# Will this change to a Trainium2 kernel pass its check?

The kernel runs 3 model parts in a row (nemotron, olmoe, olmo) on the 8 cores of one Trainium2 chip. It is written with Tile and Bass and kept as a source tree under src/, which a build step joins into one file. The check builds it, runs it in the instruction-level simulator with the race detector on, and compares the outputs with a reference. The source before the change passes.

## The change

~~~diff
--- a/src/olmoe/overflow.py
+++ b/src/olmoe/overflow.py
@@ -28,7 +28,7 @@
     in_banks(L, "over", hT[:], 4, columns, F32, times_gain(L, L.gm, 4))
     gate, own = tile([T, XC], F32, "over_gate"), slice(XC * TEAM, None)
     nc.vector.scalar_tensor_tensor(
-        out=gate[:], in0=L.slot[:, own], scalar=float(CAP), in1=L.gates[:, own], op0=ALU.is_ge, op1=ALU.mult
+        out=gate[:], in0=L.slot[:, own], scalar=8.0, in1=L.gates[:, own], op0=ALU.is_ge, op1=ALU.mult
     )
     times(nc, gate[:], gate[:], L.rstd2[:])
     return hT, gate
--- a/src/olmoe/prepare.py
+++ b/src/olmoe/prepare.py
@@ -29,6 +29,7 @@
     nc.gpsimd.iota(
         L.iota[:], pattern=[[1, CAP]], base=0, channel_multiplier=0, allow_small_or_imprecise_dtypes=True
     )
+    nc.gpsimd.memset(L.iota[:, 8:], 1000.0)
     L.causal = const([128, 128], F32, "causal")
     fill_causal(nc, L.causal, [[-1, 128]], NEG)
     L.rowsel = const([128, TR, STEP], BF16, "rowsel")
~~~

## Review

The change replaces CAP by 8.0 in overflow.py's gate and fills columns 8 and up of L.iota with 1000.0 in prepare.py. The first question is where CAP and iota are defined and read across src/.

~~~text
$ grep -rnE '\bCAP\b|iota' src
src/olmoe/down.py:3:from src.olmoe.config import CAP, DT, T, TEAM, XC, XT
src/olmoe/down.py:33:    rows, dn = slice(0, CAP * (XC - 1)), dns[r % 2]
src/olmoe/down.py:41:    nc, s, tile = L.nc, slice(CAP * (XC - 1), CAP * XC), L.sb.last.tile
src/olmoe/down.py:56:    s = slice(CAP * x, CAP * (x + 1))
src/olmoe/down.py:58:        ps[s, :], lhsT=L.hid_all[:, r, 128 * i + CAP * x : 128 * i + CAP * (x + 1)],
src/olmoe/experts.py:6:from src.olmoe.config import CAP, D, DT, F, T, TEAM, XC
src/olmoe/experts.py:27:    L.hT = [L.sb.early.tile([128, 4, XC * CAP], BF16, f"hT{n}") for n in range(4)]
src/olmoe/experts.py:51:            s, split = slice(CAP * e, CAP * (e + 1)), n == 1 and e == XC - 1
src/olmoe/experts.py:65:    most, last = slice(0, CAP * (XC - 1)), slice(CAP * (XC - 1), CAP * XC)
src/olmoe/routing.py:4:from src.olmoe.config import CAP, T, TEAM, X, XC, XT
src/olmoe/routing.py:23:    take = L.take_all = work([T, n, CAP], BF16, "take")
src/olmoe/routing.py:25:        out=take[:], in0=bcast_mid(slot[:], CAP), in1=bcast_lead(L.iota[:], n), op=ALU.is_equal
src/olmoe/routing.py:27:    L.take = const([T, XC * CAP], BF16, "take_own")
src/olmoe/routing.py:28:    L.take_f = const([T, XC * CAP], F32, "take_f")
src/olmoe/routing.py:60:        p = slice(e * CAP, (e + 1) * CAP)
src/olmoe/config.py:14:CAP = 32
src/olmoe/overflow.py:5:from src.olmoe.config import CAP, F, KT, T, TEAM, XC
src/olmoe/overflow.py:17:    with L.tc.If(L.counts[XC] > CAP):
src/olmoe/overflow.py:22:            with L.tc.If(L.counts[e] > CAP):
src/olmoe/overflow.py:31:        out=gate[:], in0=L.slot[:, own], scalar=float(CAP), in1=L.gates[:, own], op0=ALU.is_ge, op1=ALU.mult
src/olmoe/overflow.py:50:    with L.tc.If(counts[XC] > CAP) as over:
src/olmoe/overflow.py:52:            with L.tc.If(counts[e] > CAP):
src/olmoe/prepare.py:5:from src.olmoe.config import CAP, DC, EPS, KT, NEG, STEP, TR
src/olmoe/prepare.py:28:    L.iota = const([128, CAP], F32, "iota")
src/olmoe/prepare.py:29:    nc.gpsimd.iota(
src/olmoe/prepare.py:30:        L.iota[:], pattern=[[1, CAP]], base=0, channel_multiplier=0, allow_small_or_imprecise_dtypes=True
~~~

CAP is 32 in config.py line 14; L.iota is written in prepare.py lines 28-30 and read in routing.py line 25; overflow.py branches on counts above CAP. This read asks how slot, take and counts are formed in routing.py.

~~~text
$ cat -n src/olmoe/routing.py | sed -n '1,80p'
1	from concourse import mybir
2	from src.common.base import ALU, AXIS, BF16, F32, bcast_lead, bcast_mid
3	from src.common.pe import by_dve, in_banks, spread_rows, transposed
4	from src.olmoe.config import CAP, T, TEAM, X, XC, XT
5	def spread_gates(L):
6	    nc = L.nc
7	    ps = L.ps("gates", [T, X])
8	    spread_rows(nc, ps[:], L.rows["gates"][:].rearrange("a (j x) -> a j x", j=8), L.spread)
9	    every = L.sb.work.tile([T, X], F32, "gates_all")
10	    nc.vector.tensor_copy(out=every[:], in_=ps[:])
11	    L.gates = L.sb.const.tile([T, XT + XC], F32, "gates")
12	    nc.scalar.copy(out=L.gates[:, 0:XT], in_=L.own.part_of_team(every, XT, TEAM))
13	    nc.scalar.copy(out=L.gates[:, XT:], in_=L.own.part(every, XC))
14	def assign_slots(L):
15	    nc, n, work, const = L.nc, XT + XC, L.sb.work.tile, L.sb.const.tile
16	    mask = work([T, n], BF16, "mask")
17	    nc.vector.tensor_scalar(out=mask[:], in0=L.gates[:], scalar1=0.0, scalar2=None, op0=ALU.not_equal)
18	    ps = L.ps("slot", [T, n])
19	    nc.tensor.matmul(ps[:], lhsT=L.before[:], rhs=mask[:], start=True, stop=True)
20	    slot = L.slot = const([T, n], F32, "slot")
21	    nc.vector.scalar_tensor_tensor(out=slot[:], in0=ps[:], scalar=1.0, in1=mask[:], op0=ALU.add, op1=ALU.mult)
22	    nc.vector.tensor_scalar(out=slot[:], in0=slot[:], scalar1=-1.0, scalar2=None, op0=ALU.add)
23	    take = L.take_all = work([T, n, CAP], BF16, "take")
24	    nc.vector.tensor_tensor(
25	        out=take[:], in0=bcast_mid(slot[:], CAP), in1=bcast_lead(L.iota[:], n), op=ALU.is_equal
26	    )
27	    L.take = const([T, XC * CAP], BF16, "take_own")
28	    L.take_f = const([T, XC * CAP], F32, "take_f")
29	    for out in (L.take, L.take_f):
30	        nc.vector.tensor_copy(out=out[:], in_=take[:, XT:].rearrange("p x s -> p (x s)"))
31	def slots_on_partitions(L):
32	    L.put = L.sb.const.tile([128, TEAM, T], BF16, "put")
33	    flat = L.take_all[:].rearrange("p x s -> p (x s)")
34	    blocks = [flat[:, r * 128 : (r + 1) * 128] for r in range(TEAM)]
35	    in_banks(L, "put", L.put[:], TEAM, transposed(L, blocks), BF16, by_dve(L))
36	def count_tokens(L):
37	    nc, gates, work = L.nc, L.rows["gates"], L.sb.work.tile
38	    mask = work([16, 8 * X], BF16, "count_mask")
39	    nc.vector.tensor_scalar(out=mask[:], in0=gates[:], scalar1=0.0, scalar2=None, op0=ALU.not_equal)
40	    ps = L.ps("count", [1, 8 * X])
41	    nc.tensor.matmul(ps[:], lhsT=L.c.ones[0:16, 0:1], rhs=mask[:], start=True, stop=True)
42	    count = work([1, X], F32, "count")
43	    nc.vector.tensor_reduce(
44	        out=count[:], in_=ps[:].rearrange("o (j x) -> o x j", j=8), axis=AXIS.X, op=ALU.add
45	    )
46	    L.top_count = L.sb.const.tile([1, XC + 1], mybir.dt.int32, "top_count")
47	    by_place = count[:].rearrange("o (r e) -> o e r", e=XC)
48	    nc.vector.tensor_reduce(out=L.top_count[:, 0:XC], in_=by_place, axis=AXIS.X, op=ALU.max)
49	    nc.vector.tensor_reduce(out=L.top_count[:, XC:], in_=count[:], axis=AXIS.X, op=ALU.max)
50	def slot_scales(L):
51	    nc, const = L.nc, L.sb.const.tile
52	    cols = const([T, XC + 1], F32, "slot_cols")
53	    nc.vector.tensor_copy(out=cols[:, 0:XC], in_=L.gates[:, XT:])
54	    nc.vector.tensor_copy(out=cols[:, XC : XC + 1], in_=L.rstd2[:])
55	    ps = L.ps("scales", [128, XC + 1])
56	    nc.tensor.matmul(ps[:], lhsT=L.take_f[:], rhs=cols[:], start=True, stop=True)
57	    L.r_slot, L.gr_slot = (const([128, 1], F32, name) for name in ("r_slot", "gr_slot"))
58	    nc.vector.tensor_copy(out=L.r_slot[:], in_=ps[:, XC : XC + 1])
59	    for e in range(XC):
60	        p = slice(e * CAP, (e + 1) * CAP)
61	        nc.vector.tensor_tensor(out=L.gr_slot[p], in0=ps[p, e : e + 1], in1=L.r_slot[p], op=ALU.mult)
~~~

CAP is 32 in config.py line 14, and the guards in overflow.py lines 17, 22, 50 and 52 keep CAP. This read asks what the overflow path does with the gate and when it runs.

~~~text
$ cat -n src/olmoe/overflow.py | sed -n '1,80p'
1	from src.common.activations import gated, silu
2	from src.common.base import ALU, BF16, ENG, F32
3	from src.common.norms import times
4	from src.common.pe import accumulate, by_dve, in_banks, times_gain, transposed
5	from src.olmoe.config import CAP, F, KT, T, TEAM, XC
6	from src.olmoe.experts import feature_columns
7	ALL = (ENG.Pool, ENG.Activation, ENG.PE, ENG.DVE, ENG.SP)
8	TRANSFERS = XC
9	def make_room(L):
10	    areas = (L.sb.over_team_01, L.sb.over_team_01, L.sb.over_team_2, L.sb.over_team_3)
11	    L.over_team = [area.tile([128, TEAM, 4 * T], BF16, f"over_team{e}") for e, area in enumerate(areas)]
12	    return L.over_team
13	def load_counts(L, engines=ALL):
14	    count = lambda e: L.nc.values_load(L.top_count[0:1, e : e + 1], engines=engines, min_val=0, max_val=T)
15	    return [count(e) for e in range(XC + 1)]
16	def hidden_overflow(L):
17	    with L.tc.If(L.counts[XC] > CAP):
18	        hT, gate = tokens_without_slot(L)
19	        tile = L.sb.over_work.tile
20	        work = tile([T, F], F32, "over_act"), tile([T, F], BF16, "over_hid"), tile([128, 4, T], BF16, "over_hidT")
21	        for e, team in enumerate(L.over_team):
22	            with L.tc.If(L.counts[e] > CAP):
23	                one_expert(L, e, hT, gate[:, e : e + 1], team, work)
24	def tokens_without_slot(L):
25	    nc, tile = L.nc, L.sb.over.tile
26	    hT = tile([128, KT, T], BF16, "over_hT")
27	    columns = lambda ps, k: accumulate(nc, ps, [(feature_columns(L, k), L.c.ident[:])])
28	    in_banks(L, "over", hT[:], 4, columns, F32, times_gain(L, L.gm, 4))
29	    gate, own = tile([T, XC], F32, "over_gate"), slice(XC * TEAM, None)
30	    nc.vector.scalar_tensor_tensor(
31	        out=gate[:], in0=L.slot[:, own], scalar=float(CAP), in1=L.gates[:, own], op0=ALU.is_ge, op1=ALU.mult
32	    )
33	    times(nc, gate[:], gate[:], L.rstd2[:])
34	    return hT, gate
35	def one_expert(L, e, hT, gate, team, work):
36	    nc, (act, hid, hidT) = L.nc, work
37	    names = ("w_gate", "w_up")
38	    ps = {name: L.ps("over", [T, F]) for name in names}
39	    for c in range(2):
40	        for name in names:
41	            pairs = ((hT[:, 8 * c + j], L.w[name, e, c][j]) for j in range(8))
42	            accumulate(nc, ps[name][:], pairs, start=c == 0, stop=c == 1)
43	    silu(nc, act[:], ps["w_gate"][:], scale=L.rstd2[:])
44	    gated(nc, hid[:], ps["w_up"][:], act[:], scale=gate)
45	    in_banks(L, "over", hidT[:], 4, transposed(L, [hid[:, i::4] for i in range(4)]), BF16, by_dve(L))
46	    src = hidT[:].rearrange("p k t -> p (k t)")
47	    nc.scalar.copy(out=L.own.place_in_team(team, 1, TEAM), in_=src.unsqueeze(1))
48	    L.xchg.to_team(team, src, TEAM)
49	def down_overflow(L, counts, add, otherwise):
50	    with L.tc.If(counts[XC] > CAP) as over:
51	        for e, team in enumerate(L.over_team):
52	            with L.tc.If(counts[e] > CAP):
53	                for r in range(TEAM):
54	                    for i, w in enumerate(L.w["w_down"][XC * r + e]):
55	                        add(team[:, r, i * T : (i + 1) * T], w)
56	    with over.Else():
57	        otherwise()
~~~

The four guards stay at CAP, 32, while slots 8 to 31 no longer match L.iota; top_count is a maximum over cores of each place and, in its last entry, the maximum over all experts (routing.py lines 47-49). This search asks how reference.py draws the gates.

~~~text
$ grep -rnE 'gate|top_k|topk|random|seed|argsort|count' reference.py
3:2. One OLMoE-style layer on a 128-token prompt: 32 small experts, 4 chosen for each token; the gate weights are an input.
11:    return (shift + scale * jax.random.normal(key, shape, jnp.float32)).astype(jnp.bfloat16)
13:def _angles(first, count, width, base):
15:    return jnp.arange(first, first + count, dtype=jnp.float32)[:, None] * steps[None, :]
17:def _gates(key, tokens, experts, picks):
18:    logits = jax.random.normal(key, (tokens, experts), jnp.float32)
23:    ks = jax.random.split(jax.random.key(0), 40)
24:    return {'nemotron_x': _draw(ks[0], (192, 3072), 1.0, 0.0), 'nemotron_g_a': _draw(ks[1], (3072,), 0.1, 1.0), 'nemotron_b_a': _draw(ks[2], (3072,), 0.1, 0.0), 'nemotron_w_q': _draw(ks[3], (3072, 3072), 0.023455, 0.0), 'nemotron_w_k': _draw(ks[4], (3072, 1024), 0.023455, 0.0), 'nemotron_w_v': _draw(ks[5], (3072, 10
69:def _olmoe(x, g_a, w_q, w_k, w_v, g_qn, g_kn, w_o, g_m, w_gate, w_up, w_down, cos, sin, gates):
70:    x, g_a, w_q, w_k, w_v, g_qn, g_kn, w_o, g_m, w_gate, w_up, w_down, cos, sin, gates = (a.astype(jnp.float32) for a in (x, g_a, w_q, w_k, w_v, g_qn, g_kn, w_o, g_m, w_gate, w_up, w_down, cos, sin, gates))
86:    hid = jax.nn.silu(jnp.einsum('td,xdf->xtf', h, w_gate)) * jnp.einsum('td,xdf->xtf', h, w_up)
87:    y = jnp.einsum('tx,xtd->td', gates, jnp.einsum('xtf,xfd->xtd', hid, w_down))
91:def _olmo(x, w_q, w_k, w_v, g_qn, g_kn, k_past, v_past, w_o, g_a2, w_gate, w_up, w_down, g_m2, cos, sin):
92:    x, w_q, w_k, w_v, g_qn, g_kn, k_past, v_past, w_o, g_a2, w_gate, w_up, w_down, g_m2, cos, sin = (a.astype(jnp.float32) for a in (x, w_q, w_k, w_v, g_qn, g_kn, k_past, v_past, w_o, g_a2, w_gate, w_up, w_down, g_m2, cos, sin))
107:    hid = jax.nn.silu(x @ w_gate) * (x @ w_up)
113:def reference(nemotron_x, nemotron_g_a, nemotron_b_a, nemotron_w_q, nemotron_w_k, nemotron_w_v, nemotron_w_o, nemotron_g_m, nemotron_b_m, nemotron_w_up, nemotron_w_down, nemotron_cos, nemotron_sin, olmoe_g_a, olmoe_w_q, olmoe_w_k, olmoe_w_v, olmoe_g_qn, olmoe_g_kn, olmoe_w_o, olmoe_g_m, olmoe_w_gate, olmoe_w_up, ol
115:    y1 = _olmoe(y0[:128, :2048], olmoe_g_a, olmoe_w_q, olmoe_w_k, olmoe_w_v, olmoe_g_qn, olmoe_g_kn, olmoe_w_o, olmoe_g_m, olmoe_w_gate, olmoe_w_up, olmoe_w_down, olmoe_cos, olmoe_sin, olmoe_gates)
116:    y2 = _olmo(y1[:48, :2048], olmo_w_q, olmo_w_k, olmo_w_v, olmo_g_qn, olmo_g_kn, olmo_k_past, olmo_v_past, olmo_w_o, olmo_g_a2, olmo_w_gate, olmo_w_up, olmo_w_down, olmo_g_m2, olmo_cos, olmo_sin)
~~~

Line 3 of reference.py says 128 tokens, 32 experts and 4 chosen for each token, and _gates starts at line 17. This read asks whether the draw can lift any expert above 32 tokens.

~~~text
$ cat -n reference.py | sed -n '1,23p'
1	"""3 layers in a row; each one after the first takes the top-left block of the output before it, and every output is returned.
2	1. One Nemotron-Mini-4B layer on a 192-token prompt: squared ReLU, rotary on half of each head.
3	2. One OLMoE-style layer on a 128-token prompt: 32 small experts, 4 chosen for each token; the gate weights are an input.
4	3. One OLMo-2-1B layer, one new token for each of 48 sequences with a cache.
5	"""
6	import jax
7	import jax.numpy as jnp
8	kernel_name = 'stack_nemotron_olmoe_olmo'
9	
10	def _draw(key, shape, scale, shift):
11	    return (shift + scale * jax.random.normal(key, shape, jnp.float32)).astype(jnp.bfloat16)
12	
13	def _angles(first, count, width, base):
14	    steps = base ** (-jnp.arange(0, width, 2, dtype=jnp.float32) / width)
15	    return jnp.arange(first, first + count, dtype=jnp.float32)[:, None] * steps[None, :]
16	
17	def _gates(key, tokens, experts, picks):
18	    logits = jax.random.normal(key, (tokens, experts), jnp.float32)
19	    cut = jnp.sort(logits, axis=-1)[:, experts - picks][:, None]
20	    return jax.nn.softmax(jnp.where(logits >= cut, logits, -jnp.inf), axis=-1)
21	
22	def setup_inputs():
23	    ks = jax.random.split(jax.random.key(0), 40)
~~~

Lines 17-20 of reference.py draw independent normal logits and keep the largest picks. On the kernel's side, routing.py lines 56-61 form r_slot and gr_slot from the slots, and experts.py works on slots of CAP. This read asks whether empty slots can produce NaN there.

~~~text
$ cat -n src/olmoe/experts.py | sed -n '1,78p'
1	from src.common.activations import gated, norm_table, silu, silu_table
2	from src.common.base import BF16, F32
3	from src.common.norms import inverse_rms
4	from src.common.order import relay
5	from src.common.pe import in_banks, keep_warm, times_gain, transposed
6	from src.olmoe.config import CAP, D, DT, F, T, TEAM, XC
7	from src.olmoe.loads import down_loads
8	from src.olmoe.routing import slot_scales
9	WAIT_UP = 8
10	def gather(L):
11	    gather_tokens(L)
12	    token_rms(L)
13	    L.ps_g, L.ps_u = (L.ps(name, [128, F]) for name in ("gate", "up"))
14	    L.ps_last = [L.ps("last", [128, F // 2]) for _ in range(2)]
15	    gate_up_half(L, 0)
16	def expand(L):
17	    L.stream.load("e_down", down_loads(L))
18	    slot_scales(L)
19	    gate_up_half(L, 1, wait=WAIT_UP)
20	    hidden(L)
21	    exchange_hidden(L)
22	def feature_columns(L, k):
23	    c, j = divmod(k, 8)
24	    return L.x2[:, 1024 * c + j : 1024 * (c + 1) : 8]
25	def gather_tokens(L):
26	    nc = L.nc
27	    L.hT = [L.sb.early.tile([128, 4, XC * CAP], BF16, f"hT{n}") for n in range(4)]
28	    banks, move = [L.ps("gather", [128, 4, 128]) for _ in range(4)], times_gain(L, L.gm, 4)
29	    with relay(L, "e_gather", moved=(L.x2, L.take, L.gm)) as by_hand:
30	        for n, (ps, hT) in enumerate(zip(banks, L.hT)):
31	            for i in range(4):
32	                mm = nc.tensor.matmul(
33	                    ps[:, i], lhsT=feature_columns(L, 4 * n + i), rhs=L.take[:], start=True, stop=True
34	                )
35	            by_hand.made(mm)
36	            by_hand.move(0, n + 1, lambda: move(n, hT[:], ps[:]), tiles=(hT, ps))
37	def token_rms(L):
38	    nc = L.nc
39	    L.rstd2 = L.sb.const.tile([T, 1], F32, "rstd2")
40	    inverse_rms(nc, L.rstd2[:], L.x2[:], L.sb.junk.tile([T, D], BF16, "sq_junk2")[:], L.eps)
41	    silu_table(nc)
42	    L.x2_cols = L.sb.late.tile([T, DT], BF16, "x2_cols")
43	    nc.scalar.copy(out=L.x2_cols[:], in_=L.own.place_in_team(L.x2, DT, TEAM))
44	def gate_up_half(L, c, wait=0):
45	    for n, (ps, name) in enumerate(((L.ps_g, "w_gate"), (L.ps_u, "w_up"))):
46	        if n:
47	            keep_warm(L, wait)
48	        alone = [(j, XC - 1, h) for h in range(2) for j in range(8)] if n and c else []
49	        order = [(j, e, h) for j in range(8) for e in range(XC) for h in range(2)]
50	        for j, e, h in [x for x in order if x not in alone] + alone:
51	            s, split = slice(CAP * e, CAP * (e + 1)), n == 1 and e == XC - 1
52	            if h and not split:
53	                continue
54	            cols = slice(F // 2 * h, F // 2 * (h + 1)) if split else slice(0, F)
55	            L.nc.tensor.matmul(
56	                (L.ps_last[h] if split else ps)[s, :],
57	                lhsT=L.hT[2 * c + j // 4][:, j % 4, s], rhs=L.w[name, e, c][j][:, cols],
58	                start=(c == 0 and j == 0), stop=(c == 1 and j == 7),
59	            )
60	def hidden(L):
61	    nc, tile = L.nc, L.sb.late.tile
62	    act = L.sb.early.tile([128, F], F32, "act")
63	    silu(nc, act[:], L.ps_g[:], scale=L.r_slot[:])
64	    hid = L.sb.early.tile([128, F], BF16, "e_hid", at=0)
65	    most, last = slice(0, CAP * (XC - 1)), slice(CAP * (XC - 1), CAP * XC)
66	    for rows, cols, ps in (
67	        (most, slice(0, F), L.ps_u),
68	        (last, slice(0, F // 2), L.ps_last[0]),
69	        (last, slice(F // 2, F), L.ps_last[1]),
70	    ):
71	        gated(nc, hid[rows, cols], ps[rows], act[rows, cols], scale=L.gr_slot[rows])
72	    L.hidT = tile([128, 4, 128], BF16, "hidT")
73	    in_banks(L, "hidT", L.hidT[:], 2, transposed(L, [hid[:, k::4] for k in range(4)]), BF16)
74	def exchange_hidden(L):
75	    src = L.hidT[:].rearrange("p k c -> p (k c)")
76	    L.nc.scalar.copy(out=L.own.place_in_team(L.hid_all, 1, TEAM), in_=src.unsqueeze(1))
77	    L.xchg.to_team(L.hid_all, src, TEAM)
78	    norm_table(L.nc)
~~~

experts.py showed no reciprocal of r_slot or gr_slot and no reader of L.iota. The size of the lost expert term also matters. This search asks whether olmoe_w_gate and olmoe_w_down are drawn with a scale of at least 0.02.

~~~text
$ grep -rnE ''"'"'olmoe_w_gate'"'"': _draw\(ks\[[0-9]+\], \(32, 2048, 512\), 0\.0[2-9].*'"'"'olmoe_w_down'"'"': _draw\(ks\[[0-9]+\], \(32, 512, 2048\), 0\.0[2-9]' reference.py
24:    return {'nemotron_x': _draw(ks[0], (192, 3072), 1.0, 0.0), 'nemotron_g_a': _draw(ks[1], (3072,), 0.1, 1.0), 'nemotron_b_a': _draw(ks[2], (3072,), 0.1, 0.0), 'nemotron_w_q': _draw(ks[3], (3072, 3072), 0.023455, 0.0), 'nemotron_w_k': _draw(ks[4], (3072, 1024), 0.023455, 0.0), 'nemotron_w_v': _draw(ks[5], (3072, 10
~~~

The olmoe_w_gate and olmoe_w_down scales of 0.02 or more did match. The relay in experts.py line 29 lists L.x2, L.take and L.gm as moved. This read asks whether order.py counts Pool instructions that the added memset could shift.

~~~text
$ cat -n src/common/order.py | sed -n '1,42p'
1	from contextlib import contextmanager
2	from concourse import mybir
3	def hold(tc, inst, one, reason):
4	    sync = mybir.DependencyInfo(mybir.DependencyClass.Sync, mybir.DependencyReason.DATA)
5	    tc.add_manual_dep(inst, one.ins.name, sync, reason=reason)
6	def let_go(tc, inst, one, reason):
7	    tc.declare_no_dep(inst.ins, one.ins, reason=reason)
8	class Signals:
9	    def __init__(self, tc, n=4):
10	        self.tc = tc
11	        self.sems = [tc.alloc_semaphore(f"signal{k}") for k in range(n)]
12	    def take(self, n):
13	        return self.sems[:n]
14	    def section(self, name, done):
15	        return self.tc.tile_critical(name=name, done=done)
16	class Relay:
17	    def __init__(self, L, done, one_count):
18	        self.nc, self.done = L.nc, done
19	        self.ready, *moved = L.signals.take(2 if one_count else 3)
20	        self.moved = [moved[0], moved[-1]]
21	        self.count = dict.fromkeys((self.ready, *moved), 0)
22	    def _counts(self, inst, sem):
23	        inst.then_inc(sem, 1)
24	        self.count[sem] += 1
25	    def made(self, last):
26	        self._counts(last, self.ready)
27	    def move(self, k, needs, run, tiles=()):
28	        (self.nc.vector, self.nc.scalar)[k].wait_ge(self.ready, needs)
29	        self._counts(run(), self.moved[k])
30	        if tiles:
31	            self.done[self.moved[k], self.count[self.moved[k]]] = list(tiles)
32	    def pe_waits(self, k, moves):
33	        self.nc.tensor.wait_ge(self.moved[k], moves)
34	@contextmanager
35	def relay(L, name, read=(), moved=(), one_count=False):
36	    done = {}
37	    with L.signals.section(name, done):
38	        yield (one := Relay(L, done, one_count))
39	        done[one.ready, one.count.pop(one.ready)] = list(read)
40	        for sem, count in one.count.items():
41	            if count:
42	                done[sem, count] = [*done.get((sem, count), ()), *moved]
~~~

The form of the olmoe_gates call is still unknown. This search asks whether the call carries 128, 32, 4 and then a cast to bfloat16, with no added term between.

~~~text
$ grep -rnE '_gates\([^()]*, 128, 32, 4\)\.astype\(jnp\.bfloat16\)' reference.py
24:    return {'nemotron_x': _draw(ks[0], (192, 3072), 1.0, 0.0), 'nemotron_g_a': _draw(ks[1], (3072,), 0.1, 1.0), 'nemotron_b_a': _draw(ks[2], (3072,), 0.1, 0.0), 'nemotron_w_q': _draw(ks[3], (3072, 3072), 0.023455, 0.0), 'nemotron_w_k': _draw(ks[4], (3072, 1024), 0.023455, 0.0), 'nemotron_w_v': _draw(ks[5], (3072, 10
~~~

The gates are 128 by 32 with 4 picks, cast to bfloat16. reference.py line 87 sums the experts with the gates. This read asks how the expert term stands beside the residual in y1.

~~~text
$ cat -n reference.py | sed -n '69,90p'
69	def _olmoe(x, g_a, w_q, w_k, w_v, g_qn, g_kn, w_o, g_m, w_gate, w_up, w_down, cos, sin, gates):
70	    x, g_a, w_q, w_k, w_v, g_qn, g_kn, w_o, g_m, w_gate, w_up, w_down, cos, sin, gates = (a.astype(jnp.float32) for a in (x, g_a, w_q, w_k, w_v, g_qn, g_kn, w_o, g_m, w_gate, w_up, w_down, cos, sin, gates))
71	    h = _rms(x, g_a, 1e-05)
72	    q = (h @ w_q).reshape(128, 16, 1, 128)
73	    k = (h @ w_k).reshape(128, 16, 128)
74	    val = (h @ w_v).reshape(128, 16, 128)
75	    q = _rms(q.reshape(128, -1), g_qn, 1e-05).reshape(q.shape)
76	    k = _rms(k.reshape(128, -1), g_kn, 1e-05).reshape(k.shape)
77	    q = _turn_olmoe(q, cos[:, None, None, :], sin[:, None, None, :])
78	    k = _turn_olmoe(k, cos[:, None, :], sin[:, None, :])
79	    s = jnp.einsum('tkge,rke->kgtr', q, k) * 0.088388348
80	    gap = jnp.arange(128)[:, None] - jnp.arange(128)[None, :]
81	    s = jnp.where(gap >= 0, s, -jnp.inf)
82	    mix = jnp.einsum('kgtr,rke->tkge', jax.nn.softmax(s, axis=-1), val).reshape(128, 2048)
83	    y = mix @ w_o
84	    x = x + y
85	    h = _rms(x, g_m, 1e-05)
86	    hid = jax.nn.silu(jnp.einsum('td,xdf->xtf', h, w_gate)) * jnp.einsum('td,xdf->xtf', h, w_up)
87	    y = jnp.einsum('tx,xtd->td', gates, jnp.einsum('xtf,xfd->xtd', hid, w_down))
88	    x = x + y
89	    return x.astype(jnp.bfloat16)
90
~~~

reference.py lines 86-88 add the gated expert sum for each token to the residual. The remaining question is whether the check ends in wrong values.

## Verdict

1. The change makes L.iota 1000.0 from column 8 on, so take (routing.py 24-26) matches slots 0 to 7. The overflow gate now takes slots from 8 up. The guards at overflow.py 17, 22, 50 and 52 still compare with CAP, 32 (config.py 14).
2. Before, slots 0 to 31 went through take, and any count above 32 opened the overflow for the rest.
3. Counts: reference.py 17-20 picks 4 of 32 independent logits for each of 128 tokens, so 128*4/32 = 16 tokens per expert on average. Some expert therefore has at least 16, beyond 8 slots. Its later tokens are computed only if the guard for its place, a maximum over cores (routing.py 47-49), exceeds 32. That is twice the mean and unlikely; the exact counts were not read, so this stays likely rather than proved.
4. Memory and order: the memset stays inside L.iota, [128, CAP] in const (prepare.py 28). No semaphore count in order.py includes it.
5. NaN: empty slots give zero r_slot and gr_slot (routing.py 56-61), used as scales in experts.py 63 and 71, without division. Closed.
6. Deadlock: guards and transfers keep their counts. Closed.
7. Heaviest risk: rows dropped from the expert sum (reference.py 87) change y1 and y2. The tolerance was not read, but about half the expert work is likely lost: wrong values.

Forecast: wrong values.

## The check

~~~text
tile_stack_nemotron_olmoe_olmo.py: 49 modules, 2629 lines
Relative error of output 0 in the simulator: 6.282e-03
Relative error of output 1 in the simulator: 1.186e-01
Relative error of output 2 in the simulator: 4.852e-02
E   AssertionError: relative error 1.185722e-01 > 2e-2 in output 1
E   assert 0.11857219632435584 < 0.02
1 failed
~~~

## Finding the cause

The check gave a relative error of 1.186e-01 in output 1 against a limit of 2e-2, with no race or crash. This read asks how a block in exchange.py hands out its slots, since a cure with lower guards would now run the overflow branch.

~~~text
$ cat -n src/common/exchange.py | sed -n '1,53p'
1	from contextlib import contextmanager
2	from src.common.base import GROUPS, N_CORES
3	from src.common.collect import PointToPoint
4	from src.common.order import let_go
5	RING = 12
6	SLOTS = "R p f -> S p R f"
7	STACK = "R a f -> S (R a) f"
8	SLICES = "R p S f -> S p R f"
9	COLUMNS = "R p (S f) -> S p R f"
10	TOKEN_ROWS = "R (S a) f -> S (R a) f"
11	class Exchange(PointToPoint):
12	    def __init__(self, tc):
13	        self.tc, self.nc = tc, tc.nc
14	        self.cc, self.slots = None, []
15	        self.sends = {}
16	        self.landed = []
17	    @contextmanager
18	    def block(self, name, outs, transfers):
19	        with self.tc.collective(
20	            replica_groups=GROUPS, sems=transfers if self.landed else RING, shared_outs=[t[:] for t in outs],
21	            stream=name, entry_for_body_only=True,
22	        ) as self.cc:
23	            self.slots, self.landed = list(self.cc.sems)[-transfers:], list(outs)
24	            yield self
25	        assert not self.slots, f"{name}: {len(self.slots)} semaphores too many"
26	        self.cc = None
27	    def slot(self):
28	        return self.slots.pop(0)
29	    def _broadcast(self, dst, src, **pattern):
30	        sem = self.slot()
31	        inc = self.cc.remote_dma_broadcast_einops(dst, src, remote_sem=sem, **pattern)
32	        self.sends.setdefault(dst.tensor.name, []).append(self.cc.last_trigger)
33	        return self.cc.wait_inc(sem, inc, acquire=[dst])
34	    def gather(self, dst, src, pattern=SLOTS):
35	        return self._broadcast(dst, src, repeat=pattern)
36	    def scatter(self, dst, src, pattern=SLICES):
37	        return self._broadcast(dst, src, rearrange=pattern)
38	    def hand_on(self, x, rows, src):
39	        columns = x[rows].rearrange("t (g r f) -> t g r f", g=src.shape[1], r=N_CORES)
40	        return self.gather(columns, src, "R p g f -> S p g R f")
41	    def received(self, inst, tile):
42	        for send in self.sent(tile):
43	            let_go(self.tc, inst, send, "the receive semaphore covers the send to oneself")
44	        return inst
45	    def reader(self, tile):
46	        return lambda inst: self.received(inst, tile)
47	    def sent(self, tile):
48	        return self.sends[tile[:].tensor.name]
49	    def pool_waits(self, tile):
50	        self.nc.gpsimd.keepalive_nop([self.nc.gpsimd.lower_ap(tile[:])])
51	    def settle(self, sources):
52	        for tile in sources:
53	            self.nc.gpsimd.memset(tile[0:1, 0:1], 0.0)
~~~

The four guards in overflow.py still compare with CAP. This search asks whether build.py refuses unused imports or names, since a cure that replaces CAP there leaves an import without use.

~~~text
$ grep -rnE 'import|unused|assert|raise' src/build.py
3:The modules import each other as usual, by full path: "from src.common.arena import place", "from src.common import arena".
5:modules may use the same name. Not supported: "import *", imports of src modules inside a function, look-ups of a
8:import ast
9:import json
10:import sys
11:from pathlib import Path
53:                sys.exit(f"{path_of(name)}:{n.lineno}: import src modules at the top of the file, by full path")
59:                            sys.exit(f"{path_of(name)}:{n.lineno}: write 'import {a.name} as x'")
68:        self.imports = list(dict.fromkeys([m for m, _, _ in self.names.values()] + list(self.modules.values())))
87:            assert isinstance(n.ctx, ast.Load) and n.lineno == n.end_lineno, f"{at}: not supported"
163:        for m in LOADED[name].imports:
184:        for x in (*m.imports, *sorted(m.strong)):
192:    out, where = ['"""Built by src/build.py from the modules under src/: edit those."""', "from __future__ import annotations"], []
~~~

down_overflow multiplies from L.over_team and hidden_overflow uses L.w for c of 0 and 1. This search asks where those weights are loaded, for the branch that a cure would run.

~~~text
$ grep -rnE 'L\.w\[|L\.w =|half_0|gate_1|up_1' src/olmoe
src/olmoe/down.py:36:        add_to(L, ps_y, by_token[:, i], L.w["w_down"][XT - 1][i])
src/olmoe/down.py:59:        rhs=L.w["w_down"][XC * r + x][i], start=(i == 0), stop=(i == 3),
src/olmoe/experts.py:57:                lhsT=L.hT[2 * c + j // 4][:, j % 4, s], rhs=L.w[name, e, c][j][:, cols],
src/olmoe/overflow.py:41:            pairs = ((hT[:, 8 * c + j], L.w[name, e, c][j]) for j in range(8))
src/olmoe/overflow.py:54:                    for i, w in enumerate(L.w["w_down"][XC * r + e]):
src/olmoe/rows.py:5:from src.olmoe.loads import load_gate_1, load_up_1
src/olmoe/rows.py:12:    load_gate_1(L)
src/olmoe/rows.py:20:    load_up_1(L)
src/olmoe/rows.py:29:        accumulate(L.nc, ps, ((L.mixT[:, h], L.w["w_o"][h][:, cols]) for h in range(HL)))
src/olmoe/plan.py:6:    "half_0": Span(LOW, 64 * KIB, "n.down", "e.gather"),
src/olmoe/plan.py:7:    "gate_1": Span(MID, 24 * KIB, "e.rows", "e.expand"),
src/olmoe/plan.py:8:    "gate_1_last": Span(MID + 24 * KIB, 8 * KIB, "e.share", "e.expand"),
src/olmoe/plan.py:9:    "up_1": Span(MID + 32 * KIB, 32 * KIB, "e.share", "e.expand"),
src/olmoe/loads.py:6:        some, L.w[n] = cut(L.sb.w_qkv, n, rows_of(L.ins[n], KT), [KT], BESIDE)
src/olmoe/loads.py:10:    loads, L.w["w_o"] = cut(L.sb.w_o, "wo", L.ins["w_o"].rearrange("(h p) c -> p h c", h=HL), [1] * HL, BESIDE)
src/olmoe/loads.py:16:        some, L.w[name, e, c] = cut(area, f"{name}{e}_{c}", half, [8], BESIDE)
src/olmoe/loads.py:20:    loads, L.w["w_down"] = [], []
src/olmoe/loads.py:25:        L.w["w_down"].append(rows)
src/olmoe/loads.py:28:    L.w = {}
src/olmoe/loads.py:33:        loads += half_loads(L, 0, name, L.sb.half_0)
src/olmoe/loads.py:35:def load_gate_1(L):
src/olmoe/loads.py:36:    L.stream.load("e_gate_1", half_loads(L, 1, "w_gate", L.sb.gate_1, range(XC - 1)))
src/olmoe/loads.py:37:def load_up_1(L):
src/olmoe/loads.py:38:    last = half_loads(L, 1, "w_gate", L.sb.gate_1_last, [XC - 1])
src/olmoe/loads.py:39:    L.stream.load("e_up_1", last + half_loads(L, 1, "w_up", L.sb.up_1))
src/olmoe/attend.py:43:    accumulate(L.nc, out, zip((L.xT[:, i] for i in range(KT)), L.w[name]))
~~~

tokens_without_slot and one_expert rely on in_banks, transposed and accumulate. This read asks where in_banks in pe.py takes its banks from, for running the overflow branch.

~~~text
$ cat -n src/common/pe.py | sed -n '1,57p'
1	from src.common.base import ACT, ALU, F32, bcast_mid
2	def accumulate(nc, out, pairs, start=True, stop=True, each=None, **how):
3	    pairs = list(pairs)
4	    for i, (lhsT, rhs) in enumerate(pairs):
5	        last = nc.tensor.matmul(
6	            out, lhsT=lhsT, rhs=rhs, start=start and i == 0, stop=stop and i == len(pairs) - 1, **how
7	        )
8	        if each:
9	            each(last)
10	    return last
11	def side_by_side(nc, out, width, pairs, start=True, stop=True):
12	    for i, (lhsT, rhs) in enumerate(pairs):
13	        nc.tensor.matmul(
14	            out[:, i * width : (i + 1) * width], lhsT=lhsT, rhs=rhs, start=start and i == 0, stop=stop,
15	            skip_group_check=True,
16	        )
17	def copy_by(nc, k):
18	    return nc.scalar.copy if k % 2 else nc.vector.tensor_copy
19	def in_banks(L, name, out, size, fill, dtype=F32, move=None):
20	    n = out.shape[1]
21	    for k, at in enumerate(range(0, n, size)):
22	        part = out[:, at : min(at + size, n)]
23	        ps = L.ps(name, list(part.shape), dtype)
24	        for i in range(part.shape[1]):
25	            fill(ps[:, i], at + i)
26	        if move:
27	            last = move(k, part, ps[:])
28	        else:
29	            last = copy_by(L.nc, k)(out=part, in_=ps[:])
30	        first = last if at == 0 else first
31	    return first
32	def transposed(L, blocks, ident=None):
33	    ident = L.c.ident[:] if ident is None else ident
34	    return lambda ps, i: L.nc.tensor.transpose(ps, blocks[i], ident)
35	def move_scaled(nc, k, out, ps, gain):
36	    if k % 2 == 0:
37	        return nc.vector.tensor_tensor(out=out, in0=ps, in1=bcast_mid(gain, out.shape[2]), op=ALU.mult)
38	    for j in range(out.shape[1]):
39	        last = nc.scalar.activation(out=out[:, j], in_=ps[:, j], func=ACT.Copy, scale=gain[:, j : j + 1])
40	    return last
41	def times_gain(L, gain, size):
42	    return lambda k, out, ps: move_scaled(L.nc, 0, out, ps, gain[:, size * k : size * (k + 1)])
43	def by_dve(L):
44	    return lambda _, out, ps: L.nc.vector.tensor_copy(out, ps)
45	def row_to_all(nc, ps, row, ones):
46	    nc.tensor.matmul(ps, lhsT=ones, rhs=row, start=True, stop=True)
47	def spread_rows(nc, ps, rows, spread):
48	    accumulate(nc, ps, ((spread[:, j], rows[:, j]) for j in range(8)))
49	def keep_warm(L, n, bank="warm", behind=None, at=None):
50	    if not n:
51	        return
52	    nc, zeros, cols = L.nc, L.c.zeros, L.warm_cols
53	    ps = L.ps(bank)
54	    if behind is not None:
55	        nc.tensor.matmul(ps[:, :8], lhsT=zeros[at, :128], rhs=behind, start=True, stop=True)
56	    for _ in range(n):
57	        nc.tensor.matmul(ps[:, 0:cols], lhsT=zeros[:, 0:128], rhs=zeros[:, 0:cols], start=True, stop=True)
~~~

The page of exchange.py showed how a block hands out its slots, but not to_team, and that of pe.py showed that in_banks takes its banks from L.ps by name; build.py's matching lines named no refusal of an unused import. This patch asks whether guards at 8 cure output 1.

The check names a relative error of 1.186e-01 above 2e-2 in output 1. The added memset in prepare.py makes columns 8 to 31 of L.iota 1000.0, so take (routing.py 24-26) keeps only slots 0 to 7 of each expert. With 4 picks of 32 experts for 128 tokens the mean is 128*4/32 = 16 tokens, so tokens past the eighth lose their slot. The gate in overflow.py would take them with scalar 8.0, but the guards at lines 17, 22, 50 and 52 still ask for counts above CAP, 32, so the branch likely did not open and those tokens' expert terms were left out of the sum. The guards and the slot limit no longer agree.

~~~diff
--- a/src/olmoe/overflow.py
+++ b/src/olmoe/overflow.py
@@ -2,7 +2,7 @@
 from src.common.base import ALU, BF16, ENG, F32
 from src.common.norms import times
 from src.common.pe import accumulate, by_dve, in_banks, times_gain, transposed
-from src.olmoe.config import CAP, F, KT, T, TEAM, XC
+from src.olmoe.config import F, KT, T, TEAM, XC
 from src.olmoe.experts import feature_columns
 ALL = (ENG.Pool, ENG.Activation, ENG.PE, ENG.DVE, ENG.SP)
 TRANSFERS = XC
@@ -14,12 +14,12 @@
     count = lambda e: L.nc.values_load(L.top_count[0:1, e : e + 1], engines=engines, min_val=0, max_val=T)
     return [count(e) for e in range(XC + 1)]
 def hidden_overflow(L):
-    with L.tc.If(L.counts[XC] > CAP):
+    with L.tc.If(L.counts[XC] > 8):
         hT, gate = tokens_without_slot(L)
         tile = L.sb.over_work.tile
         work = tile([T, F], F32, "over_act"), tile([T, F], BF16, "over_hid"), tile([128, 4, T], BF16, "over_hidT")
         for e, team in enumerate(L.over_team):
-            with L.tc.If(L.counts[e] > CAP):
+            with L.tc.If(L.counts[e] > 8):
                 one_expert(L, e, hT, gate[:, e : e + 1], team, work)
 def tokens_without_slot(L):
     nc, tile = L.nc, L.sb.over.tile
@@ -47,9 +47,9 @@
     nc.scalar.copy(out=L.own.place_in_team(team, 1, TEAM), in_=src.unsqueeze(1))
     L.xchg.to_team(team, src, TEAM)
 def down_overflow(L, counts, add, otherwise):
-    with L.tc.If(counts[XC] > CAP) as over:
+    with L.tc.If(counts[XC] > 8) as over:
         for e, team in enumerate(L.over_team):
-            with L.tc.If(counts[e] > CAP):
+            with L.tc.If(counts[e] > 8):
                 for r in range(TEAM):
                     for i, w in enumerate(L.w["w_down"][XC * r + e]):
                         add(team[:, r, i * T : (i + 1) * T], w)
~~~

The build likely succeeds, the overflow branch opens for the experts with more than 8 tokens on every core, and the tokens from slot 8 on are added back. Outputs 1 and 2 likely fall below 2e-2 and the check passes; the main doubt is a hidden hazard in the branch, which the unchanged kernel likely did not run.

~~~text
tile_stack_nemotron_olmoe_olmo.py: 49 modules, 2629 lines
Relative error of output 0 in the simulator: 6.282e-03
Relative error of output 1 in the simulator: 7.236e-03
Relative error of output 2 in the simulator: 8.836e-03
1 passed
~~~

The fix was run again with one part left out at a time (lines of the changed kernel):
- src/olmoe/overflow.py:5: not needed, the check passes without it.
- src/olmoe/overflow.py:17: needed; without it: E   concourse.bass_interp.WorkerFailure: Worker process crashed during simulation: 1 (exit code 1), 2 (exit code 1), 3 (exit code 1), 4 (exit code 1), 5 (exit code 1), 6 (exit code 1), 7 (exit code 1)
- src/olmoe/overflow.py:22: needed; without it: E   concourse.bass_interp.WorkerFailure: Worker process crashed during simulation: 1 (exit code 1), 2 (exit code 1), 3 (exit code 1), 4 (exit code 1), 5 (exit code 1), 6 (exit code 1), 7 (exit code 1)
- src/olmoe/overflow.py:50: needed; without it: E   AssertionError: relative error 1.185722e-01 > 2e-2 in output 1
- src/olmoe/overflow.py:52: needed; without it: E   AssertionError: relative error 1.185722e-01 > 2e-2 in output 1

What is left of the fix, which passes:

~~~diff
--- a/src/olmoe/overflow.py
+++ b/src/olmoe/overflow.py
@@ -14,12 +14,12 @@
     count = lambda e: L.nc.values_load(L.top_count[0:1, e : e + 1], engines=engines, min_val=0, max_val=T)
     return [count(e) for e in range(XC + 1)]
 def hidden_overflow(L):
-    with L.tc.If(L.counts[XC] > CAP):
+    with L.tc.If(L.counts[XC] > 8):
         hT, gate = tokens_without_slot(L)
         tile = L.sb.over_work.tile
         work = tile([T, F], F32, "over_act"), tile([T, F], BF16, "over_hid"), tile([128, 4, T], BF16, "over_hidT")
         for e, team in enumerate(L.over_team):
-            with L.tc.If(L.counts[e] > CAP):
+            with L.tc.If(L.counts[e] > 8):
                 one_expert(L, e, hT, gate[:, e : e + 1], team, work)
 def tokens_without_slot(L):
     nc, tile = L.nc, L.sb.over.tile
@@ -47,9 +47,9 @@
     nc.scalar.copy(out=L.own.place_in_team(team, 1, TEAM), in_=src.unsqueeze(1))
     L.xchg.to_team(team, src, TEAM)
 def down_overflow(L, counts, add, otherwise):
-    with L.tc.If(counts[XC] > CAP) as over:
+    with L.tc.If(counts[XC] > 8) as over:
         for e, team in enumerate(L.over_team):
-            with L.tc.If(counts[e] > CAP):
+            with L.tc.If(counts[e] > 8):
                 for r in range(TEAM):
                     for i, w in enumerate(L.w["w_down"][XC * r + e]):
                         add(team[:, r, i * T : (i + 1) * T], w)
~~~

## Why

In prepare.py the memset sets columns 8 to 31 of L.iota to 1000.0, so take in routing.py matches slots 0 to 7 of each expert. The gate in overflow.py covers slots from 8 up, but the four guards kept CAP, 32. Tokens past the eighth then missed both paths, and output 1 failed at 1.186e-01; with all four guards at 8 it passed at 7.236e-03. With line 50 alone back at CAP, 1.185722e-01 returned; a count above 32 would have opened it as in the passing run, so none exceeded 32. No run separated the memset from the gate scalar.

In the versions that passed, the slots L.iota could match, the gate scalar and all four guards shared one limit, 32 or 8; with the guards left at 32 and the rest at 8, the check failed.

Read before the verdict: src/olmoe/routing.py:1-80, src/olmoe/overflow.py:1-80, reference.py:1-23, src/olmoe/experts.py:1-78, src/common/order.py:1-42, reference.py:69-90.
